# Will this change to a Trainium2 kernel pass its check?

The kernel runs 3 model parts in a row (vith, stable3, phimoe) on the 8 cores of one Trainium2 chip. It is written with Tile and Bass and kept as a source tree under src/, which a build step joins into one file. The check builds it, runs it in the instruction-level simulator with the race detector on, and compares the outputs with a reference. The source before the change passes.

## The change

~~~diff
--- a/src/common/sems.py
+++ b/src/common/sems.py
@@ -13,7 +13,7 @@
     "xo",
     "r_mix", "r_h20", "r_h20b", "r_h21", "r_h22",
     "r_in0", "r_in1", "r_in2", "r_in3", "r_in2b", "r_in3b", "r_m", "r_m2",
-    "r_n1", "r_n2", "r_h", "r_res",
+    "r_n1", "r_n2", "r_h", "r_h1", "r_res",
     "r_y00", "r_y01", "r_y02", "r_y10", "r_y11", "r_y12", "r_y20", "r_y21",
     "t_mix", "t_h20", "t_h2", "t_n", "t_h", "t_y", "t_cr",
     "t_p0", "t_p1", "t_p2", "t_q0", "t_q1", "t_m",
--- a/src/common/stream.py
+++ b/src/common/stream.py
@@ -2,7 +2,7 @@
 from src.stable3 import plan as stable3
 from src.vith import plan as vith
 ORDER = vith.FIRST + vith.SECOND + stable3.SMALL + phimoe.EARLY + vith.W_O + stable3.EARLY + vith.THIRD
-ORDER += phimoe.FIRST + phimoe.MIDDLE + stable3.LATE + phimoe.MIDDLE_B + phimoe.LATE_A0 + phimoe.LATE_B + phimoe.LATE_A1
+ORDER += phimoe.FIRST + phimoe.MIDDLE + stable3.LATE + phimoe.MIDDLE_B + phimoe.LATE_B + phimoe.LATE_A0 + phimoe.LATE_A1
 N = {name: n for n, name in enumerate(ORDER)}
 def load(k, name, dst, src, window=16, eng=None, **how):
     n, eng = N[name], eng or k.sp
--- a/src/phimoe/experts.py
+++ b/src/phimoe/experts.py
@@ -54,14 +54,15 @@
         lo = c * 1024 + u * 512
         yield slot[:, u, :], T.back2[:, i * 128 : i * 128 + 128], T.yx2[:, lo : lo + 512], True, True
 def landed(k, eng, last):
-    for n in range(N[last] - 7, N[last] + 1):
+    for n in range(N[last] - 11, N[last] + 1):
         eng.wait_ge(k.s.ld[n % 16], 16 * (n // 16 + 1))
 def ring(k, q, a, d):
     s = k.s
     return ((k.act, s.a_free, s.a_full, a, k.pa[a % 2]), (k.dve, s.d_free, s.d_full, d, k.pd[d % 2]))[q % 2]
 def gather(k, a, d):
-    s, n = k.s, N["hall"]
-    k.pe.wait_ge(s.ld[n % 16], 16 * (n // 16 + 1))
+    s = k.s
+    for n in (N["hall0"], N["hall1"]):
+        k.pe.wait_ge(s.ld[n % 16], 16 * (n // 16 + 1))
     for q in range(4):
         eng, free, full, n, slot = ring(k, q, a, d)
         k.pe.wait_ge(free, max(n - 1, 0))
--- a/src/phimoe/load.py
+++ b/src/phimoe/load.py
@@ -44,8 +44,9 @@
 def late(k, after_a):
     t, w = k.t, k.ins["phimoe_w_down"]
     k.sp.wait_ge(k.s.a_full, after_a)
-    k.sp.wait_ge(k.s.r_h, PAIR_GAIN)
-    load(k, "hall", t.hall[:], k.hall[:, :, :], window=8)
+    for i, arrived in enumerate((k.s.r_h, k.s.r_h1)):
+        k.sp.wait_ge(arrived, PAIR_GAIN)
+        load(k, f"hall{i}", t.hall[:, i], k.hall[:, i, :], window=8)
     for h in range(2):
         cols = slice(h * 1024, h * 1024 + 1024)
         load(k, f"dn02{h}", t.w_dn_a1[:, 0, cols], w[0, 256:384, cols], window=8)
--- a/src/phimoe/norm.py
+++ b/src/phimoe/norm.py
@@ -1,15 +1,16 @@
 from src.common import norm
 from src.common.exchange import SENT, push
 from src.phimoe.config import ROWS
+def part(k, n, after_a, quarters):
+    k.dve.wait_ge(k.s.a_free, after_a)
+    return norm.part(k, n, k.t.y1[ROWS, :2048], ROWS, 2048, quarters)
 def root(k, n, after_a):
-    for c in range(4):
-        k.dve.wait_ge(k.s.a_free, after_a[c // 2])
-        last = norm.part(k, n, k.t.y1[ROWS, :2048], ROWS, 2048, [c])
-    norm.root(k, n, ROWS, last)
+    norm.root(k, n, ROWS, part(k, n, after_a, range(2, 4)))
 def send(k, n):
     for sem in (k.s.t_p1, k.s.t_p2):
         k.dve.wait_ge(sem, 2 * SENT)
     norm.center(k, n, k.t.y1[ROWS, :2048], ROWS, k.t.h[ROWS, :])
     k.pool.wait_ge(k.s.n_xn, n + 1)
-    push(k, k.hall[:, :, :], k.t.h[ROWS, :], k.s.r_h, k.s.t_h, repeat="R (i p) n -> S (R p) i n", sizes={"i": 2})
+    for i, recv in enumerate((k.s.r_h, k.s.r_h1)):
+        push(k, k.hall[:, i, :], k.t.h[32 + 16 * i : 48 + 16 * i, :], recv, k.s.t_h, repeat="R p n -> S (R p) n")
 
--- a/src/phimoe/plan.py
+++ b/src/phimoe/plan.py
@@ -45,5 +45,5 @@
 MIDDLE_B = [f"up{x}{i}" for i in range(PIECES // 2 - 1, PIECES) for x in range(2)]
 LATE_A0 = ["dn00", "dn01"]
 LATE_B = [f"dn1{j}" for j in range(3)]
-LATE_A1 = ["hall", "dn020", "dn021", "dn03", "dn13"]
+LATE_A1 = ["hall0", "hall1", "dn020", "dn021", "dn03", "dn13"]
 
--- a/src/schedule.py
+++ b/src/schedule.py
@@ -8,7 +8,7 @@
 def settle(k):
     s, pool = k.s, k.pool
     vith_sends = (s.t_mix, 2), (s.t_h20, 1), (s.t_h2, 3), (s.t_n, 2), (s.t_p0, 2), (s.t_p1, 2), (s.t_p2, 2)
-    other_sends = (s.t_q0, 4), (s.t_q1, 4), (s.t_h, 1), (s.t_m, 2), (s.t_y, 10), (s.t_cr, 3), (s.hello, 1)
+    other_sends = (s.t_q0, 4), (s.t_q1, 4), (s.t_h, 2), (s.t_m, 2), (s.t_y, 10), (s.t_cr, 3), (s.hello, 1)
     for sem, n in vith_sends + other_sends:
         pool.wait_ge(sem, SENT * n)
 def store(k, out, src):
--- a/src/stable3/order.py
+++ b/src/stable3/order.py
@@ -7,11 +7,11 @@
 from src.stable3 import attend, finish, out_proj, qkv
 from src.vith import finish as vith_finish
 from src.vith import order as vith_order
-def chunk(k, i, c, a, d, held):
-    if c % 2 == 0:
-        return out_proj.project(k, i, c, a, held), d
-    d = out_proj.project(k, i, c, d, held)
-    out_proj.send(k, i, c // 2, a, d)
+def chunk(k, i, c, a, d, held, ring):
+    n = out_proj.project(k, i, c, (a, d)[ring], held, ring)
+    a, d = (a, n) if ring else (n, d)
+    if c % 2:
+        out_proj.send(k, i, c // 2, a, d)
     return a, d
 def scores(k, i, a, d, cols):
     for b in range(2):
@@ -25,49 +25,45 @@
     u = t + 1
     def also(place, a, d):
         return extra[place](a, d) if place in extra else (a, d)
-    a = qkv.project(k, "qk", t, a)
-    rows = a
-    a = qkv.project(k, "v", t, a)
+    a = rows = qkv.project(k, "qk", t, a)
     qkv.rotate(k, t, rows)
-    d = also("v", a, d)[1]
+    d = qkv.project(k, "v", t, d, by=k.dve)
+    a, d = also("v", a, d)
     qkv.project(k, "qk", u, a + 1, range(5))
     cols = qkv.columns(k, t, a)
     if t == 0:
         warm.table(k, FN.Exp)
     a = rows = qkv.project(k, "qk", u, a + 1, range(5, 10))
     a, d = also("qk", a, d)
+    qkv.rotate(k, u, rows)
     d = scored = scores(k, t, a, d, cols)
     a, d = also("scores", a, d)
-    qkv.project(k, "v", u, a, range(6))
-    qkv.rotate(k, u, rows)
-    d = lifted = attend.lift_tile(k, t, d, scored)
-    a = qkv.project(k, "v", u, a, range(6, 10))
+    a = qkv.project(k, "v", u, a)
     if t == 2:
         phimoe_load.late(k, a)
+    a = cols = qkv.columns(k, u, a)
+    d = lifted = attend.lift_tile(k, t, d, scored)
     a = weighed = weights(k, t, a, lifted)
-    a = cols = qkv.columns(k, u, a)
     a, d = also("weights", a, d)
+    d = attend.row_max(k, u, 0, d, cols)
+    a, d = also("maxima", a, d)
+    d = scored = attend.row_max(k, u, 1, d, cols)
     d = mixed = attend.values(k, t, d, weighed)
-    a, d = also("values", a, d)
-    d = attend.row_max(k, u, 0, d, cols)
+    d = lifted = attend.lift_tile(k, u, d, scored)
     a = flipped = out_proj.flip_mix(k, t, a, mixed)
-    d = scored = attend.row_max(k, u, 1, d, cols)
-    a, d = also("mix", a, d)
-    a, d = chunk(k, t, 0, a, d, flipped)
-    d = lifted = attend.lift_tile(k, u, d, scored)
     if t == 0:
         k.act.wait_ge(k.s.t_p0, 2 * SENT)
-    a, d = chunk(k, t, 1, a, d, flipped)
     a = weighed = weights(k, u, a, lifted)
-    a, d = chunk(k, t, 2, a, d, flipped)
+    for c, ring in enumerate((1, 0, 1)):
+        a, d = chunk(k, t, c, a, d, flipped, ring)
     d = mixed = attend.values(k, u, d, weighed)
-    a, d = chunk(k, t, 3, a, d, flipped)
+    a, d = chunk(k, t, 3, a, d, flipped, 0)
     a = flipped = out_proj.flip_mix(k, u, a, mixed)
     a, d = also("last", a, d)
     for c in range(4):
-        a, d = chunk(k, u, c, a, d, flipped)
-        if t == 0 and c == 0:
-            qkv.order_tokens(k, 1)
+        a, d = chunk(k, u, c, a, d, flipped, c % 2)
+    if t == 0:
+        qkv.order_tokens(k, 1)
     return a, d
 def first(k, a, d, y0):
     def second_rows(a, d):
@@ -79,9 +75,9 @@
     def third_rows(a, d):
         return a, vith_order.fold(k, 2, d)
     phimoe_load.middle_b(k)
-    a, d = pair(k, 0, a, d, v=second_rows, values=second_columns, last=third_rows)
+    a, d = pair(k, 0, a, d, v=second_rows, scores=second_columns, last=third_rows)
+    phimoe_load.late_b(k, d)
     phimoe_load.late_a0(k)
-    phimoe_load.late_b(k, d)
     vith_finish.send_rows(k, y0, (2, 0), d)
     return a, d
 def second(k, a, d, y1):
@@ -89,16 +85,18 @@
     def fold(a, d):
         a = finish.fold_rows(k, len(rows), a)
         rows.append(a)
-        if len(rows) == 2:
+        if len(rows) == 1:
+            phimoe_norm.part(k, 9, a, range(2))
+        else:
             finish.give_credit(k, a)
             phimoe_finish.send_input(k, a)
             finish.send_rows(k, y1, a)
         return a, d
     def norm(a, d):
-        phimoe_norm.root(k, 9, rows)
+        phimoe_norm.root(k, 9, rows[1])
         return a, d
     def send(a, d):
         phimoe_norm.send(k, 9)
         return a, d
-    return pair(k, 2, a, d, qk=fold, scores=fold, weights=norm, values=send)
+    return pair(k, 2, a, d, v=fold, qk=fold, weights=norm, maxima=send)
 
--- a/src/stable3/out_proj.py
+++ b/src/stable3/out_proj.py
@@ -12,9 +12,9 @@
     k.act.wait_ge(s.a_full, a + 1)
     k.act.copy(T.mT3[:, i % 2], out).then_inc(s.a_free, 1)
     return a + 1
-def project(k, i, c, n, after_a):
+def project(k, i, c, n, after_a, ring):
     s, T, pe = k.s, k.t, k.pe
-    eng, free, full, ps = ((k.act, s.a_free, s.a_full, k.pa), (k.dve, s.d_free, s.d_full, k.pd))[c % 2]
+    eng, free, full, ps = ((k.act, s.a_free, s.a_full, k.pa), (k.dve, s.d_free, s.d_full, k.pd))[ring]
     ps, sent = ps[n % 2], (s.t_q0, s.t_q1)[i % 2]
     if c == 0:
         pe.wait_ge(s.a_free, after_a)
--- a/src/stable3/qkv.py
+++ b/src/stable3/qkv.py
@@ -23,13 +23,14 @@
     pool.memset(T.qk3[:, :, :HEADS, 80:82].bitcast(I32), 0)
     pool.memset(T.qk3[:, :, HEADS:, 80:82].bitcast(I32), ONE)
     pool.memset(T.qk3[:, :, :, 82:].bitcast(I32), 0).then_inc(k.s.cst_d, 1)
-def project(k, part, t, n, js=range(KT)):
-    s, T, pe, act = k.s, k.t, k.pe, k.act
-    slot, parts = k.pa[n % 2], {"qk": (0, 1), "v": (2,)}[part]
+def project(k, part, t, n, js=range(KT), by=None):
+    s, T, pe, act = k.s, k.t, k.pe, by or k.act
+    free, full, ring = (s.d_free, s.d_full, k.pd) if by else (s.a_free, s.a_full, k.pa)
+    slot, parts = ring[n % 2], {"qk": (0, 1), "v": (2,)}[part]
     if js[0] == 0:
         pe.wait_ge(s.hn, t + 1)
         pe.wait_ge(s.cb_d, 10)
-        pe.wait_ge(s.a_free, max(n - 1, 0))
+        pe.wait_ge(free, max(n - 1, 0))
     for j in js:
         tokens = T.hn[:, j, t * 128 : t * 128 + 128]
         for u, x in enumerate(parts):
@@ -38,12 +39,12 @@
         return n
     for u, x in enumerate(parts):
         op = pe.matmul(slot[:, u, :320], T.rows4[:], T.row3[:, :, x * 160 : x * 160 + 160], start=False, stop=True)
-    op.then_inc(s.a_full, 1)
+    op.then_inc(full, 1)
     act.wait_ge(s.cst_d, 3)
-    act.wait_ge(s.a_full, n + 1)
+    act.wait_ge(full, n + 1)
     heads = slot[:, : len(parts), :320].rearrange("p s (h e) -> p s h e", e=80)
     if part == "v":
-        act.copy(T.v3[:, t, :, :80], heads[:, 0]).then_inc(s.a_free, 1)
+        (act.tensor_copy if by else act.copy)(T.v3[:, t, :, :80], heads[:, 0]).then_inc(free, 1)
     else:
         act.wait_ge(s.rp, 2 * max(t - 1, 0))
         rot, rest = (x.rearrange("p (s h) e -> p s h e", s=2) for x in (T.rot[:, t % 2], T.qk3[:, t]))
~~~

## Review

The change reorders the stable3 pair, splits the hall exchange into two receive semaphores, and swaps load order. Which steps stand ahead of which on each engine in the pair order in src/stable3/order.py before the change?

~~~text
$ cat -n src/stable3/order.py | sed -n '1,80p'
1	from src.common import warm
2	from src.common.exchange import SENT
3	from src.common.types import FN
4	from src.phimoe import finish as phimoe_finish
5	from src.phimoe import load as phimoe_load
6	from src.phimoe import norm as phimoe_norm
7	from src.stable3 import attend, finish, out_proj, qkv
8	from src.vith import finish as vith_finish
9	from src.vith import order as vith_order
10	def chunk(k, i, c, a, d, held):
11	    if c % 2 == 0:
12	        return out_proj.project(k, i, c, a, held), d
13	    d = out_proj.project(k, i, c, d, held)
14	    out_proj.send(k, i, c // 2, a, d)
15	    return a, d
16	def scores(k, i, a, d, cols):
17	    for b in range(2):
18	        d = attend.row_max(k, i, b, d, cols)
19	    return d
20	def weights(k, i, a, lifted):
21	    for b in range(2):
22	        a = attend.weights(k, i, b, a, lifted)
23	    return a
24	def pair(k, t, a, d, **extra):
25	    u = t + 1
26	    def also(place, a, d):
27	        return extra[place](a, d) if place in extra else (a, d)
28	    a = qkv.project(k, "qk", t, a)
29	    rows = a
30	    a = qkv.project(k, "v", t, a)
31	    qkv.rotate(k, t, rows)
32	    d = also("v", a, d)[1]
33	    qkv.project(k, "qk", u, a + 1, range(5))
34	    cols = qkv.columns(k, t, a)
35	    if t == 0:
36	        warm.table(k, FN.Exp)
37	    a = rows = qkv.project(k, "qk", u, a + 1, range(5, 10))
38	    a, d = also("qk", a, d)
39	    d = scored = scores(k, t, a, d, cols)
40	    a, d = also("scores", a, d)
41	    qkv.project(k, "v", u, a, range(6))
42	    qkv.rotate(k, u, rows)
43	    d = lifted = attend.lift_tile(k, t, d, scored)
44	    a = qkv.project(k, "v", u, a, range(6, 10))
45	    if t == 2:
46	        phimoe_load.late(k, a)
47	    a = weighed = weights(k, t, a, lifted)
48	    a = cols = qkv.columns(k, u, a)
49	    a, d = also("weights", a, d)
50	    d = mixed = attend.values(k, t, d, weighed)
51	    a, d = also("values", a, d)
52	    d = attend.row_max(k, u, 0, d, cols)
53	    a = flipped = out_proj.flip_mix(k, t, a, mixed)
54	    d = scored = attend.row_max(k, u, 1, d, cols)
55	    a, d = also("mix", a, d)
56	    a, d = chunk(k, t, 0, a, d, flipped)
57	    d = lifted = attend.lift_tile(k, u, d, scored)
58	    if t == 0:
59	        k.act.wait_ge(k.s.t_p0, 2 * SENT)
60	    a, d = chunk(k, t, 1, a, d, flipped)
61	    a = weighed = weights(k, u, a, lifted)
62	    a, d = chunk(k, t, 2, a, d, flipped)
63	    d = mixed = attend.values(k, u, d, weighed)
64	    a, d = chunk(k, t, 3, a, d, flipped)
65	    a = flipped = out_proj.flip_mix(k, u, a, mixed)
66	    a, d = also("last", a, d)
67	    for c in range(4):
68	        a, d = chunk(k, u, c, a, d, flipped)
69	        if t == 0 and c == 0:
70	            qkv.order_tokens(k, 1)
71	    return a, d
72	def first(k, a, d, y0):
73	    def second_rows(a, d):
74	        d = vith_order.fold(k, 1, d)
75	        vith_finish.norm_group(k, 8, 1, d)
76	        return a, d
77	    def second_columns(a, d):
78	        return a, vith_finish.flip_group(k, 8, 1, d)
79	    def third_rows(a, d):
80	        return a, vith_order.fold(k, 2, d)
~~~

The lines gave the old pair order: both v projections sit on the a ring and chunk 0 and 2 on the a ring. In the change, v of tile t moves to the d ring and chunk rings vary. Which buffers, waits and increments do project, rotate, columns and order_tokens in src/stable3/qkv.py use?

~~~text
$ cat -n src/stable3/qkv.py | sed -n '1,80p'
1	from src.common.exchange import GAIN
2	from src.common.flip import blocks
3	from src.common.stream import N
4	from src.common.types import I32, ONE, OP
5	from src.stable3.config import HEADS, KT
6	def order_tokens(k, g):
7	    s, T = k.s, k.t
8	    k.pool.wait_ge((s.r_n1, s.r_n2)[g], GAIN)
9	    for t in range(2 * g, 2 * g + 2):
10	        src = T.alln[:, g, :, :, t % 2 * 16 : t % 2 * 16 + 16].rearrange("p r j q -> p j r q")
11	        k.pool.tensor_copy(T.hn[:, :, t * 128 : t * 128 + 128].rearrange("p j (r q) -> p j r q", r=8), src).then_inc(s.hn, 1)
12	def prepare(k, after_a):
13	    T, pool = k.t, k.pool
14	    pool.memset(T.mix3[:, :, 320:], 0.0)
15	    for n in ("cos", "sin"):
16	        pool.wait_ge(k.s.ld[N[n] % 16], 16 * (N[n] // 16 + 1))
17	    for h in range(2):
18	        half = slice(h * 10, h * 10 + 10)
19	        pool.tensor_copy(T.cs[:, :, half], T.angles[:, 0])
20	        pool.tensor_scalar(T.sn[:, :, half], T.angles[:, 1], 2.0 * h - 1.0, None, OP.mult)
21	    pool.wait_ge(k.s.a_full, after_a)
22	    pool.memset(T.v3[:, :, :, 80:81], 1.0)
23	    pool.memset(T.qk3[:, :, :HEADS, 80:82].bitcast(I32), 0)
24	    pool.memset(T.qk3[:, :, HEADS:, 80:82].bitcast(I32), ONE)
25	    pool.memset(T.qk3[:, :, :, 82:].bitcast(I32), 0).then_inc(k.s.cst_d, 1)
26	def project(k, part, t, n, js=range(KT)):
27	    s, T, pe, act = k.s, k.t, k.pe, k.act
28	    slot, parts = k.pa[n % 2], {"qk": (0, 1), "v": (2,)}[part]
29	    if js[0] == 0:
30	        pe.wait_ge(s.hn, t + 1)
31	        pe.wait_ge(s.cb_d, 10)
32	        pe.wait_ge(s.a_free, max(n - 1, 0))
33	    for j in js:
34	        tokens = T.hn[:, j, t * 128 : t * 128 + 128]
35	        for u, x in enumerate(parts):
36	            pe.matmul(slot[:, u, :320], tokens, T.w3[:, j, x], start=j == 0, stop=False)
37	    if js[-1] < KT - 1:
38	        return n
39	    for u, x in enumerate(parts):
40	        op = pe.matmul(slot[:, u, :320], T.rows4[:], T.row3[:, :, x * 160 : x * 160 + 160], start=False, stop=True)
41	    op.then_inc(s.a_full, 1)
42	    act.wait_ge(s.cst_d, 3)
43	    act.wait_ge(s.a_full, n + 1)
44	    heads = slot[:, : len(parts), :320].rearrange("p s (h e) -> p s h e", e=80)
45	    if part == "v":
46	        act.copy(T.v3[:, t, :, :80], heads[:, 0]).then_inc(s.a_free, 1)
47	    else:
48	        act.wait_ge(s.rp, 2 * max(t - 1, 0))
49	        rot, rest = (x.rearrange("p (s h) e -> p s h e", s=2) for x in (T.rot[:, t % 2], T.qk3[:, t]))
50	        act.copy(rot, heads[:, :, :, :20])
51	        act.copy(rest[:, :, :, 20:80], heads[:, :, :, 20:]).then_inc(s.a_free, 1)
52	    return n + 1
53	def rotate(k, t, after_a):
54	    s, T, dve = k.s, k.t, k.dve
55	    cs, sn = (x[:, t, :].unsqueeze(1).to_broadcast([128, 8, 20]) for x in (T.cs, T.sn))
56	    rot, turn = T.rot[:, t % 2], T.turn
57	    dve.wait_ge(s.cst_d, 3)
58	    dve.wait_ge(s.a_free, after_a)
59	    dve.wait_ge(s.rp, 2 * t)
60	    dve.tensor_tensor(turn[:, 0], rot, cs, OP.mult)
61	    dve.tensor_tensor(turn[:, 1, :, :10], rot[:, :, 10:], sn[:, :, :10], OP.mult)
62	    dve.tensor_tensor(turn[:, 1, :, 10:], rot[:, :, :10], sn[:, :, 10:], OP.mult).then_inc(s.rp, 1)
63	    dve.wait_ge(s.rp, 2 * t + 1)
64	    dve.tensor_tensor(T.qk3[:, t, :, :20], turn[:, 0], turn[:, 1], OP.add).then_inc(s.rp, 1)
65	def columns(k, t, a):
66	    s, T = k.s, k.t
67	    out = blocks(k.pa[a % 2], 8, 128)
68	    k.pe.wait_ge(s.rp, 2 * t + 2)
69	    k.pe.wait_ge(s.a_free, max(a - 1, 0))
70	    for i in range(8):
71	        op = k.pe.transpose(out[:, i, :], T.qk3[:, t, i, :], T.eye[:])
72	    op.then_inc(s.a_full, 1)
73	    k.act.wait_ge(s.a_full, a + 1)
74	    k.act.copy(T.qkT3[:, :, t * 128 : t * 128 + 128], out).then_inc(s.a_free, 1)
75	    return a + 1
~~~

The order.py lines printed the old pair order, with row_max, lift_tile, weights and values called from attend. Which tiles, PSUM banks and semaphores do those functions in src/stable3/attend.py read, write and wait on?

~~~text
$ cat -n src/stable3/attend.py | sed -n '1,80p'
1	from src.common.flip import blocks
2	from src.common.softmax import exp_scores, lift, multiply, neg_max, weigh
3	from src.common.types import AX
4	from src.stable3.config import HEADS
5	def tile(x, h, i):
6	    return x[:, h, i * 128 : i * 128 + 128]
7	def weights_of(k, i, b):
8	    T = k.t
9	    return ((T.P3a0, T.P3a1), (T.P3b0, T.P3b1))[i % 2][b]
10	def row_max(k, i, b, d, after_a):
11	    T, ps, n = k.t, k.pd[d % 2], (i + 1) * 128
12	    k.pe.wait_ge(k.s.a_free, after_a)
13	    pieces = []
14	    for x in range(2):
15	        h = 2 * b + x
16	        pieces.append((ps[:, x, :n], tile(T.qkT3, h, i), T.qkT3[:, HEADS + h, :n], True, False))
17	        pieces.append((ps[:, x, n - 128 : n], T.eye[:], T.low[:], False, True))
18	    return neg_max(k, d, pieces, ps[:, :, :n], T.qk3[:, i, 2 * b : 2 * b + 2, 80], AX.X)
19	def lift_tile(k, i, d, scored):
20	    T, flat = k.t, blocks(k.pd[d % 2], 4, 128)
21	    return lift(k, d, max(scored, d - 1), flat, [T.qk3[:, i, h, :] for h in range(HEADS)], flat, T.qkT3[:, :HEADS, i * 128 : i * 128 + 128])
22	def weights(k, i, b, a, after_d):
23	    T, ps, n = k.t, k.pa[a % 2], (i + 1) * 128
24	    k.pe.wait_ge(k.s.d_free, after_d)
25	    pieces = []
26	    for x in range(2):
27	        h = 2 * b + x
28	        for j in range(i + 1):
29	            pieces.append((ps[:, x, j * 128 : j * 128 + 128], tile(T.qkT3, HEADS + h, j), tile(T.qkT3, h, i), True, j < i))
30	        pieces.append((ps[:, x, n - 128 : n], T.eye[:], T.lowT[:], False, True))
31	    return exp_scores(k, a, pieces, [(weights_of(k, i, b)[:, :, :n], ps[:, :, :n])])
32	def values(k, i, d, after_a):
33	    s, T, pe = k.s, k.t, k.pe
34	    sums = k.pd[d % 2][:, 0, :324].rearrange("p (h e) -> p h e", e=81)
35	    pe.wait_ge(s.a_free, after_a)
36	    pe.wait_ge(s.d_free, max(d - 1, 0))
37	    pieces = [(sums[:, h, :], tile(weights_of(k, i, h // 2), h % 2, j), T.v3[:, j, h, :], j == 0, j == i) for h in range(HEADS) for j in range(i + 1)]
38	    multiply(k, pieces).then_inc(s.d_full, 1)
39	    return weigh(k, d, 4 + i, sums, 4, T.mix3[:, i, :320].rearrange("p (h e) -> p h e", e=80))
~~~

Those lines gave the sides in qkv.py and attend.py: values waits a_free for its weights and d_free only to its own count minus one, and v3 was copied on ACT. Which counts and waits guard the chunks, their tiles and their sends in src/stable3/out_proj.py when the ring is free to change?

~~~text
$ cat -n src/stable3/out_proj.py | sed -n '1,60p'
1	from src.common.exchange import GAIN, SENT, scatter_tile
2	from src.common.flip import blocks
3	from src.common.stream import N
4	def flip_mix(k, i, a, after_d):
5	    s, T, pe = k.s, k.t, k.pe
6	    out = blocks(k.pa[a % 2], 3, 128)
7	    pe.wait_ge(s.d_free, after_d)
8	    pe.wait_ge(s.a_free, max(a - 1, 0))
9	    for j in range(3):
10	        op = pe.transpose(out[:, j, :], T.mix3[:, i, j * 128 : j * 128 + 128], T.eye[:])
11	    op.then_inc(s.a_full, 1)
12	    k.act.wait_ge(s.a_full, a + 1)
13	    k.act.copy(T.mT3[:, i % 2], out).then_inc(s.a_free, 1)
14	    return a + 1
15	def project(k, i, c, n, after_a):
16	    s, T, pe = k.s, k.t, k.pe
17	    eng, free, full, ps = ((k.act, s.a_free, s.a_full, k.pa), (k.dve, s.d_free, s.d_full, k.pd))[c % 2]
18	    ps, sent = ps[n % 2], (s.t_q0, s.t_q1)[i % 2]
19	    if c == 0:
20	        pe.wait_ge(s.a_free, after_a)
21	        pe.wait_ge(s.cst, 5)
22	        for w in ("w_o30", "w_o31", "w_o32"):
23	            pe.wait_ge(s.ld[N[w] % 16], 16 * (N[w] // 16 + 1))
24	    pe.wait_ge(free, max(n - 1, 0))
25	    for u in range(2):
26	        lo = c * 640 + u * 320
27	        for j in range(3):
28	            op = pe.matmul(ps[:, u, :320], T.mT3[:, i % 2, j, :], T.w_o3[:, j, lo : lo + 320], start=j == 0, stop=j == 2)
29	    op.then_inc(full, 1)
30	    eng.wait_ge(full, n + 1)
31	    if i >= 2:
32	        eng.wait_ge(sent, 2 * SENT)
33	    out = T.part3[:, i % 2, c * 640 : c * 640 + 640].rearrange("p (u n) -> p u n", u=2)
34	    (eng.copy if eng is k.act else eng.tensor_copy)(out, ps[:, :, :320]).then_inc(free, 1)
35	    return n + 1
36	def arrived(k, i):
37	    s = k.s
38	    return ((s.r_in2, s.r_in3), (s.r_in2b, s.r_in3b))[i % 2]
39	def send(k, i, h, after_a, after_d):
40	    s, T = k.s, k.t
41	    cols = slice(h * 1280, h * 1280 + 1280)
42	    if i == 1 and h == 1:
43	        k.pool.wait_ge(s.hn, 4)
44	    if i == 2 and h == 0:
45	        k.pool.wait_ge(s.cr2, GAIN)
46	    k.pool.wait_ge(s.a_free, after_a)
47	    k.pool.wait_ge(s.d_free, after_d)
48	    scatter_tile(k, T.inbox3[:, i % 2, cols], T.part3[:, i % 2, cols], arrived(k, i)[h], (s.t_q0, s.t_q1)[i % 2])
~~~

The lines in attend.py showed calls to neg_max, lift, multiply, exp_scores and weigh. Which waits and increments do these helpers in src/common/softmax.py put on PE, ACT and DVE, and on which scratch memory?

~~~text
$ cat -n src/common/softmax.py | sed -n '1,80p'
1	from src.common.types import FN, OP, SCALE
2	def multiply(k, pieces):
3	    for out, lhsT, rhs, start, stop in pieces:
4	        op = k.pe.matmul(out, lhsT, rhs, start=start, stop=stop)
5	    return op
6	def neg_max(k, d, pieces, scores, out, axis):
7	    s = k.s
8	    k.pe.wait_ge(s.d_free, max(d - 1, 0))
9	    multiply(k, pieces).then_inc(s.d_full, 1)
10	    k.dve.wait_ge(s.d_full, d + 1)
11	    k.dve.tensor_reduce(out, scores, axis, OP.max, negate=True).then_inc(s.d_free, 1)
12	    return d + 1
13	def lift(k, d, after, blocks, sources, moved, out):
14	    s = k.s
15	    k.pe.wait_ge(s.d_free, after)
16	    for i, src in enumerate(sources):
17	        op = k.pe.transpose(blocks[:, i, :], src, k.t.eye[:])
18	    op.then_inc(s.d_full, 1)
19	    k.dve.wait_ge(s.d_full, d + 1)
20	    k.dve.tensor_copy(out, moved).then_inc(s.d_free, 1)
21	    return d + 1
22	def exp_scores(k, a, pieces, moves):
23	    s = k.s
24	    k.pe.wait_ge(s.a_free, max(a - 1, 0))
25	    multiply(k, pieces).then_inc(s.a_full, 1)
26	    k.act.wait_ge(s.a_full, a + 1)
27	    for out, scores in moves:
28	        op = k.act.activation(out, scores, FN.Exp, scale=SCALE)
29	    op.then_inc(s.a_free, 1)
30	    return a + 1
31	def weigh(k, d, n, sums, count, out):
32	    s, dve = k.s, k.dve
33	    r = k.t.rcp[:, n % 2, :count]
34	    dve.wait_ge(s.d_full, d + 1)
35	    dve.reciprocal(r, sums[:, :, 80]).then_inc(s.rv, 1)
36	    dve.wait_ge(s.rv, n + 1)
37	    dve.tensor_tensor(out, sums[:, :, :80], r.unsqueeze(2).to_broadcast([128, count, 80]), OP.mult).then_inc(s.d_free, 1)
38	    return d + 1
~~~

The diff showed late waiting r_h and then r_h1 in src/phimoe/load.py before the loads of hall0 and hall1. What do middle_b, late_a0, late_b and late wait on before their loads, and into which tiles do they load?

~~~text
$ cat -n src/phimoe/load.py | sed -n '1,70p'
1	import concourse.bass as bass
2	from src.common.exchange import GAIN, PAIR_GAIN, SENT
3	from src.common.stream import load
4	from src.phimoe import experts
5	from src.phimoe.config import PIECES
6	from src.phimoe.plan import FIRST, MIDDLE, MIDDLE_B
7	from src.vith.load import column
8	def early(k):
9	    column(k, "g_p", k.ins["phimoe_g_m"])
10	    column(k, "b_p", k.ins["phimoe_b_m"])
11	    gates = k.ins["phimoe_gates"].rearrange("(i p) x -> p i x", p=128)
12	    load(k, "gates", k.t.gates[:], gates[:, :, bass.ds(k.pid * 2, 2)])
13	    load(k, "gates_all", k.t.gates_all[:], gates)
14	def piece(k, n, x, i, window):
15	    T, m = k.t, 16 // PIECES
16	    w = k.ins[f"phimoe_w_{n}"][x].rearrange("(p j) n -> p j n", p=128)[:, m * i : m * i + m]
17	    load(k, f"{n}{x}{i}", experts.block(k, n, x, slice(m * i, m * i + m)), w, window=window)
18	def first(k, after_d):
19	    k.sp.wait_ge(k.s.d_full, after_d)
20	    k.sp.wait_ge(k.s.r_h22, GAIN)
21	    for name in FIRST:
22	        piece(k, "gate", int(name[4]), int(name[5]), 4)
23	def middle(k, after_a):
24	    k.sp.wait_ge(k.s.a_free, after_a)
25	    k.sp.wait_ge(k.s.cb_d, 10)
26	    k.sp.wait_ge(k.s.r_in0, 2 * GAIN)
27	    for name in MIDDLE:
28	        piece(k, name[:-2], int(name[-2]), int(name[-1]), 5)
29	def middle_b(k):
30	    k.sp.wait_ge(k.s.r_n1, GAIN)
31	    for name in MIDDLE_B:
32	        piece(k, "up", int(name[2]), int(name[3]), 5)
33	def late_a0(k):
34	    k.sp.wait_ge(k.s.hn, 4)
35	    for j in range(2):
36	        load(k, f"dn0{j}", k.t.w_dn_a0[:, j], k.ins["phimoe_w_down"][0, j * 128 : j * 128 + 128, :], window=4)
37	def late_b(k, after_d):
38	    t, w = k.t, k.ins["phimoe_w_down"]
39	    for sem in (k.s.t_p1, k.s.t_p2, k.s.t_q1):
40	        k.sp.wait_ge(sem, 2 * SENT)
41	    k.sp.wait_ge(k.s.d_full, after_d)
42	    for j in range(3):
43	        load(k, f"dn1{j}", t.w_dn_b[:, j], w[1, j * 128 : j * 128 + 128, :], window=4)
44	def late(k, after_a):
45	    t, w = k.t, k.ins["phimoe_w_down"]
46	    k.sp.wait_ge(k.s.a_full, after_a)
47	    k.sp.wait_ge(k.s.r_h, PAIR_GAIN)
48	    load(k, "hall", t.hall[:], k.hall[:, :, :], window=8)
49	    for h in range(2):
50	        cols = slice(h * 1024, h * 1024 + 1024)
51	        load(k, f"dn02{h}", t.w_dn_a1[:, 0, cols], w[0, 256:384, cols], window=8)
52	    for x in range(2):
53	        load(k, f"dn{x}3", t.w_dn_a1[64 * x : 64 * x + 64, 1], w[x, 384:, :], window=8)
54	    experts.landed(k, k.sp, "dn13")
~~~

The diff showed the lists LATE_A0, LATE_B and LATE_A1 in src/phimoe/plan.py. Which names and counts do the other lists there hold?

~~~text
$ cat -n src/phimoe/plan.py | sed -n '1,60p'
1	from concourse import mybir
2	from src.common.types import BF, F32
3	from src.phimoe.config import PIECES, SLOTS
4	TENSORS = {
5	    "gates": (8352, (128, 2, 2), BF, 0, 8),
6	    "gates_all": (8896, (128, 2, 16), BF, 0, 8),
7	    "chosen_all": (8960, (128, 2, 16), BF, 4, 8),
8	    "gates_f": (11808, (128, 4), F32, 4, 8),
9	    "chosen": (11840, (128, 4), F32, 4, 8),
10	    "chosen_b": (11872, (128, 4), BF, 4, 8),
11	    "count": (11904, (128, 1), mybir.dt.int32, 4, 8),
12	    "route": (11936, (128, 72), F32, 4, 8),
13	    "pick": (12224, (128, 2, 128), BF, 4, 8),
14	    "pick_g": (12736, (128, 2, 128), BF, 4, 8),
15	    "place_b": (13248, (128, 2, 16), BF, 4, 8),
16	    "slot": (13312, (128, 2), F32, 4, 9),
17	    "places": (14144, (16, 2, 128), BF, 4, 9),
18	    "w_gate0": (75776, (128, 16, 448), BF, 3, 8),
19	    "w_gate1": (90112, (128, 12, 448), BF, 3, 8),
20	    "w_gate1b": (100864, (128, 4, 448), BF, 4, 8),
21	    "w_upm": (104448, (128, 2, 16, 448), BF, 4, 8),
22	    "w_dn_b": (62720, (128, 3, 2048), BF, 7, 8),
23	    "w_dn_a0": (190336, (128, 2, 2048), BF, 7, 8),
24	    "w_dn_a1": (39936, (128, 2, 2048), BF, 8, 8),
25	    "h": (58624, (64, 2048), BF, 7, 7),
26	    "hall": (31744, (128, 2, 2048), BF, 8, 8),
27	    "seats": (186496, (16, 16, SLOTS), BF, 8, 9),
28	    "hid_rows": (4768, (128, 512), BF, 8, 8),
29	    "sg": (48128, (128, 448), F32, 8, 8),
30	    "hid4": (29696, (128, 4, 128), BF, 8, 8),
31	    "hxT": (25600, (128, 16, 128), BF, 8, 8),
32	    "yx": (16384, (128, 2048), BF, 8, 9),
33	    "backs": (50944, (128, 8, 256), BF, 8, 9),
34	    "inbox4": (200576, (128, 2, 8, 128), BF, 8, 9),
35	    "res": (198528, (128, 2, 256), BF, 7, 9),
36	    "y2": (199552, (128, 2, 2, 128), BF, 8, 9),
37	    "part4": (133120, (128, 2, 2048), BF, 8, 9),
38	    "yx2": (141312, (128, 2048), BF, 8, 9),
39	    "extra": (145408, (128, 2048), BF, 8, 9),
40	    "back2": (149504, (128, 256), BF, 8, 9),
41	}
42	EARLY = ["g_p", "b_p", "gates", "gates_all"]
43	FIRST = [f"gate0{i}" for i in range(PIECES)] + [f"gate1{i}" for i in range(PIECES - 2)]
44	MIDDLE = [f"gate1{i}" for i in range(PIECES - 2, PIECES)] + [f"up{x}{i}" for i in range(PIECES // 2 - 1) for x in range(2)]
45	MIDDLE_B = [f"up{x}{i}" for i in range(PIECES // 2 - 1, PIECES) for x in range(2)]
46	LATE_A0 = ["dn00", "dn01"]
47	LATE_B = [f"dn1{j}" for j in range(3)]
48	LATE_A1 = ["hall", "dn020", "dn021", "dn03", "dn13"]
~~~

The out_proj.py lines showed send(1, 1) holding the pool queue for hn 4 (lines 42-43), while order_tokens(k, 1), itself on pool, moves behind all four chunks. Open hazards: this pool order, v3 on DVE, twelve-back landed. Which lines in src/ increment or await hn?

~~~text
$ grep -rnE '\bhn\b|order_tokens' src
src/stable3/order.py:70:            qkv.order_tokens(k, 1)
src/stable3/plan.py:12:    "hn": (200576, (128, 10, 512), BF, 4, 7),
src/stable3/out_proj.py:43:        k.pool.wait_ge(s.hn, 4)
src/stable3/qkv.py:6:def order_tokens(k, g):
src/stable3/qkv.py:11:        k.pool.tensor_copy(T.hn[:, :, t * 128 : t * 128 + 128].rearrange("p j (r q) -> p j r q", r=8), src).then_inc(s.hn, 1)
src/stable3/qkv.py:30:        pe.wait_ge(s.hn, t + 1)
src/stable3/qkv.py:34:        tokens = T.hn[:, j, t * 128 : t * 128 + 128]
src/common/sections.py:5:        "bcol rows4 angles raw3 w3 tmp3 alln hn w_o3 gates gates_f chosen chosen_b count route pick pick_g place_b slot places gates_all "
src/common/sections.py:9:        "eye low lowT sel eps st mv rcp x1 inbox y0 n1 nT row3 rows4 w3 alln hn w_o3 w_upm cs sn P3a0 P3a1 P3b0 P3b1 part3 "
src/common/sections.py:13:        "eye low lowT sel eps st mv rcp y0 row3 rows4 w3 hn w_o3 cs sn P3a0 P3a1 P3b0 P3b1 part3 y1 qkT3 qk3 v3 mix3 inbox3 "
src/common/sems.py:11:    "hn",
src/vith/order.py:193:    qkv3.order_tokens(k, 0)
src/phimoe/load.py:34:    k.sp.wait_ge(k.s.hn, 4)
~~~

The order of instructions on pool decides the hazard only if the pool object takes instructions in the order of the Python lines. Where is k.pool bound in src/, and is any block or Tile call around it that could reorder?

~~~text
$ grep -rnE 'pool ?=|\.gpsimd|self\.(pool|dve|act|pe|sp)\b|TileContext|tile_critical|no_reorder|Block\(' src
src/stable3/qkv.py:13:    T, pool = k.t, k.pool
src/schedule.py:9:    s, pool = k.s, k.pool
src/schedule.py:28:    with tc.tile_critical(name="vith", done=done):
src/schedule.py:36:    with tc.tile_critical(name="first", done=done):
src/schedule.py:42:    with tc.tile_critical(name="second", done=done):
src/schedule.py:49:    with tc.tile_critical(name="third", done=done):
src/common/consts.py:22:    t, s, dve, pool = k.t, k.s, k.dve, k.pool
src/common/kernel.py:8:    k.pe, k.act, k.dve, k.pool, k.sp = nc.tensor, nc.scalar, nc.vector, nc.gpsimd, nc.sync
src/vith/norm2.py:16:    s, T, pool = k.s, k.t, k.pool
src/vith/out_proj.py:7:    s, T, pool = k.s, k.t, k.pool
~~~

The hn grep showed order_tokens(k, 0) at src/vith/order.py line 193 and no other caller than order.py line 70. What stands around line 193, and do fold, loads and order there add anything to hn beyond two increments?

~~~text
$ cat -n src/vith/order.py | sed -n '140,196p'
140	    norm2.add_bias(k, 6)
141	    prep.scale_up(k)
142	    warm.table(k, FN.Gelu_apprx_tanh)
143	    some = k.t.raw3[:, 0, 0].rearrange("p j c -> p (j c)")[:, :512]
144	    warm.keep_d(k, d, some, 8)
145	    a, d = norm2.first_columns(k, 0, a, d)
146	    k.pe.wait_ge(k.s.a_free, a - 1)
147	    for _ in range(3):
148	        k.pe.matmul(k.pa[a % 2][:, 0, :], k.t.eye[:], some, start=True, stop=True)
149	    return a, d
150	def fold(k, g, d):
151	    d = finish.fold_group(k, g, d)
152	    finish.give_credit(k, g, d)
153	    return d
154	def mlp_groups(k, a, d, y0):
155	    blocks, held = (a, d), []
156	    for i in range(2):
157	        for f in range(HID):
158	            a = mlp.up(k, 0, GROUPS[0], f, a, i, blocks)
159	            if i == 0 and f == 2:
160	                a, d = second = norm2.first_columns(k, 1, a, d)
161	            if i and f in (1, 3):
162	                weights.combine(k, 2 + f // 2)
163	        blocks = second
164	        held.append(a)
165	    phimoe_load.middle(k, a)
166	    for i in range(2):
167	        a, d = mlp.down(k, 0, i, a, d, held[i])
168	        mlp.send(k, 0, i, a, d)
169	        for j in ((4, 5), (6, 7))[i]:
170	            weights.combine(k, j)
171	    for f in range(HID):
172	        a = mlp.up(k, 1, GROUPS[1], f, a)
173	        if f % 2 == 0 and f < 4:
174	            weights.combine(k, 8 + f // 2)
175	    held = a
176	    sends = []
177	    for i in range(2):
178	        a, d = mlp.down(k, 1, i, a, d, held, None if i else lambda d: fold(k, 0, d))
179	        if i == 0:
180	            finish.norm_group(k, 7, 0, d)
181	        sends.append((i, a, d))
182	    for f in range(HID):
183	        a = mlp.up(k, 2, GROUPS[2], f, a)
184	        if f == 0:
185	            d = finish.flip_group(k, 7, 0, d)
186	            for i, *held in sends:
187	                mlp.send(k, 1, i, *held)
188	            finish.send_rows(k, y0, (1,), d)
189	            route.choose(k, d)
190	        if f == 2:
191	            d = route.places(k, d)
192	    stable3_load.late(k, a)
193	    qkv3.order_tokens(k, 0)
194	    qkv3.prepare(k, a)
195	    d = route.flip_places(k, d)
196	    held = a
~~~

The pool grep showed src/common/kernel.py line 8 binding engines. Is pool the plain gpsimd engine there, with no deferral?

~~~text
$ cat -n src/common/kernel.py | sed -n '1,50p'
1	from contextlib import ExitStack
2	from types import SimpleNamespace
3	from src.common import arena
4	from src.common.sems import NAMES
5	def open_kernel(tc, ins, outs):
6	    nc = tc.nc
7	    k = SimpleNamespace(tc=tc, nc=nc, ins=ins, outs=outs, close=ExitStack())
8	    k.pe, k.act, k.dve, k.pool, k.sp = nc.tensor, nc.scalar, nc.vector, nc.gpsimd, nc.sync
9	    k.s = SimpleNamespace(**{n: tc.alloc_semaphore(n) for n in NAMES})
10	    k.s.ld = [tc.alloc_semaphore(f"ld{i}") for i in range(16)]
11	    arena.place(k)
12	    return k
~~~

kernel.py binds pool directly to nc.gpsimd; vith/order.py lines 140 to 196 show order_tokens(k, 0) and no other hn increment. The tile_critical lines of src/schedule.py in the pool grep did not show whether order inside a section is kept. Which page in docs/ describes the instruction order within tile_critical or how one engine executes its queue?

~~~text
$ grep -rnE 'tile_critical|in program order|in order' docs
(library or docs, not printed)
~~~

The grep gave docs pages saying that a critical body is raw Bass and that the GpSimd queue is strict FIFO. Does the changed kernel stop on the pool wait for hn 4?

## Verdict

1. The change moves order_tokens(k, 1) behind all four chunks of tile u and reorders the pair, the loads and the hall push.
2. Before, order.py lines 67-70 ran it after chunk 0, ahead of chunk 3, whose send(k, 1, 1) makes pool wait for hn 4 (out_proj.py 42-43).
3. hn rises only at qkv.py line 11, two per order_tokens call: group 0 at vith/order.py 193, group 1 at order.py 70. Now pool reaches the wait with hn at 2, and the two missing increments stand behind it on pool. kernel.py line 8 binds pool to nc.gpsimd; section bodies are raw Bass and that queue is FIFO. This weighs most, and fires: deadlock.
4. v3 on DVE: values waits d_free for d-1 (attend.py 36), and four row_max counts come after the v copy: closed.
5. landed: LATE_B, LATE_A0 and LATE_A1 hold 3+2+6 = 11 loads; twelve are awaited: closed.

Forecast: deadlock.

## The check

~~~text
tile_stack_vith_stable3_phimoe.py: 45 modules, 1927 lines
E   concourse.bass_interp.DeadlockException: Deadlock detected!
Core 7 deadlocked waiting for Sem163 (t_q1), sem=16 is_ge 32 in I-4383
Core 7 deadlocked waiting for Sem123 (hn), sem=2 is_ge 4 in I-4374
Core 7 deadlocked waiting for Sem101 (a_full), sem=84 is_ge 85 in I-7378
Core 7 deadlocked waiting for Sem123 (hn), sem=2 is_ge 3 in I-7352
Core 7 deadlocked waiting for Sem102 (a_free), sem=84 is_ge 85 in I-7383
(cores stuck: [0, 1, 2, 3, 4, 5, 6, 7]; every core's waits and its program are in check.log)
1 failed
~~~

## Finding the cause

The run stopped as asked: all eight cores are stuck, and on core 7, whose waits are printed, hn is 2 where 4 is awaited and t_q1 stands at 16 where 32 is awaited. The patch returns order_tokens(k, 1) to its place after chunk 0. Does the kernel then pass with the other reorderings kept?

The message names hn at 2 with a wait for 4, hn at 2 with a wait for 3, and t_q1 at 16 with a wait for 32. out_proj.send(k, 1, 1) puts the wait for hn 4 on pool (out_proj.py lines 42-43). The increments come from order_tokens (qkv.py line 11), two per group, also on pool. The change in src/stable3/order.py moved order_tokens(k, 1) behind the loop of four chunks, hence behind that wait on the same in-order queue. Group 0 has given 2, so pool never gets further. The second t_q1 send is then missing, so late_b's wait for t_q1 32 on the sync engine holds, and PE's wait for hn 3 in project("qk", 2) holds, with ACT and DVE likely waiting behind PE.

~~~diff
--- a/src/stable3/order.py
+++ b/src/stable3/order.py
@@ -62,8 +62,8 @@
     a, d = also("last", a, d)
     for c in range(4):
         a, d = chunk(k, u, c, a, d, flipped, c % 2)
-    if t == 0:
-        qkv.order_tokens(k, 1)
+        if t == 0 and c == 0:
+            qkv.order_tokens(k, 1)
     return a, d
 def first(k, a, d, y0):
     def second_rows(a, d):
~~~

The kernel likely passes: pool runs both copies of order_tokens(k, 1) before send(k, 1, 1), hn reaches 4, and t_q1 reaches 32. The remaining risk is the split hall push, whose counts on r_h and r_h1 no printed line has confirmed.

~~~text
tile_stack_vith_stable3_phimoe.py: 45 modules, 1927 lines
Relative error of output 0 in the simulator: 3.502e-03
Relative error of output 1 in the simulator: 5.018e-03
Relative error of output 2 in the simulator: 6.048e-03
1 passed
~~~

## Why

The changed src/stable3/order.py called order_tokens(k, 1) after all four chunks of tile 1. Chunk 3 calls out_proj.send(k, 1, 1), which first makes pool wait for hn to reach 4. The last two increments of hn come from order_tokens(k, 1), also on pool, so they stood behind the wait they had to satisfy. The run ended in DeadlockException with all eight cores stuck, and core 7 shows hn at 2 where 4 was awaited. The one patch put the call back after chunk 0, left the rest of the change as it was, and passed, which isolates this position as the cause. In these runs, the order with pool's last two hn increments behind pool's own wait for hn 4 deadlocked, while the order with them ahead of it passed, both before the change and in the patched version.

Read before the verdict: src/stable3/order.py:1-80, src/stable3/qkv.py:1-80, src/stable3/attend.py:1-80, src/stable3/out_proj.py:1-60, src/common/softmax.py:1-80, src/phimoe/load.py:1-70, src/phimoe/plan.py:1-60, src/vith/order.py:140-196, src/common/kernel.py:1-50.
